# Will this change to a Trainium2 kernel pass its check?

The kernel runs 3 model parts in a row (starcoder3, gmlpb, pe) on the 8 cores of one Trainium2 chip. It is written with Tile and Bass and kept as a source tree under src/, which a build step joins into one file. The check builds it, runs it in the instruction-level simulator with the race detector on, and compares the outputs with a reference. The source before the change passes.

## The change

~~~diff
--- a/src/common/norm.py
+++ b/src/common/norm.py
@@ -1,22 +1,22 @@
 from src.common.kit import BF, F32, I32, ALU, AX, EPS
 SEED, C0, C1 = float(0x5F1FFFF9), 1.68191391, 0.703952253
-def rsqrt(s, v, y, t, w, ready=()):
+def rsqrt(s, v, y, t, ready=()):
     d = s.dve
     d.wait(*ready)
     chain = lambda ins: d.wait(d.mark(ins))
-    chain(d.e.tensor_scalar(v, v, EPS, None, ALU.add))
+    chain(d.e.tensor_scalar(v, v, 0.0, EPS, ALU.max, ALU.add))
     chain(d.e.tensor_scalar(t.bitcast(I32), v.bitcast(I32), 1, None, ALU.logical_shift_right))
     chain(d.e.tensor_scalar(y.bitcast(I32), t.bitcast(I32), -1.0, SEED, ALU.mult, ALU.add))
     for c0, c1 in ((C0, C1), (1.5, 0.5)):
         chain(d.e.tensor_tensor(t, y, v, ALU.mult))
         chain(d.e.scalar_tensor_tensor(t, t, -c1, y, ALU.mult, ALU.mult))
         chain(d.e.scalar_tensor_tensor(y, t, c0, y, ALU.add, ALU.mult))
-def rsqrt1(s, v, y, t, w, sign=1.0):
+def rsqrt1(s, v, y, t, w):
     d = s.dve
     chain = lambda ins: d.wait(d.mark(ins))
-    d.e.tensor_scalar(w[:, 0:1], v, -C1 * sign, -C1 * EPS, ALU.mult, ALU.add)
-    d.e.tensor_scalar(w[:, 1:2], v, -0.5 * sign, -0.5 * EPS, ALU.mult, ALU.add)
-    chain(d.e.tensor_scalar(v, v, sign, EPS, ALU.mult, ALU.add))
+    d.e.tensor_scalar(w[:, 0:1], v, -C1, -C1 * EPS, ALU.mult, ALU.add)
+    d.e.tensor_scalar(w[:, 1:2], v, -0.5, -0.5 * EPS, ALU.mult, ALU.add)
+    chain(d.e.tensor_scalar(v, v, EPS, None, ALU.add))
     chain(d.e.tensor_scalar(t.bitcast(I32), v.bitcast(I32), 1, None, ALU.logical_shift_right))
     chain(d.e.tensor_scalar(y.bitcast(I32), t.bitcast(I32), -1.0, SEED, ALU.mult, ALU.add))
     for i, c0 in enumerate((C0, 1.5)):
@@ -29,16 +29,17 @@
     chain(d.e.tensor_reduce(c[:, 0:2], got.rearrange("p R t -> p t R"), AX.X, ALU.add))
     chain(d.e.tensor_scalar(c[:, 0:2], c[:, 0:2], 1.0 / width, None, ALU.mult))
     chain(d.e.scalar_tensor_tensor(c[:, 2:3], c[:, 0:1], c[:, 0:1], c[:, 1:2], ALU.mult, ALU.subtract))
-    rsqrt1(s, c[:, 2:3], c[:, 3:4], c[:, 4:5], c[:, 5:7], -1.0)
+    chain(d.e.tensor_scalar(c[:, 2:3], c[:, 2:3], -1.0, 0.0, ALU.mult, ALU.max))
+    rsqrt1(s, c[:, 2:3], c[:, 3:4], c[:, 4:5], c[:, 5:7])
 def finish(s, got, tot, small, n, width, arrived):
     d = s.dve
     d.wait(arrived)
     d.wait(d.mark(d.e.tensor_reduce(tot, got.rearrange("p R i t -> p i t R"), AX.X, ALU.add)))
     d.wait(d.mark(d.e.tensor_scalar(tot, tot, 1.0 / width, None, ALU.mult)))
-    var, y, t, w = (small[:, i, :n] for i in range(4))
+    var, y, t = (small[:, i, :n] for i in range(3))
     d.wait(d.mark(d.e.tensor_tensor(t, tot[:, :, 0], tot[:, :, 0], ALU.mult)))
     m = d.mark(d.e.tensor_tensor(var, tot[:, :, 1], t, ALU.subtract))
-    rsqrt(s, var, y, t, w, [m])
+    rsqrt(s, var, y, t, [m])
 def spread(s, vals, hilo, rows, out, rings):
     dve, pe, act, tiles = s.dve, s.pe, s.act, vals.shape[1]
     dve.wait(dve.mark(dve.e.tensor_copy(hilo[:, :, :, 0], vals)))
--- a/src/pe/enter.py
+++ b/src/pe/enter.py
@@ -15,7 +15,7 @@
     dve.wait(dve.mark(last))
     for t in range(TILES):
         last = dve.e.bn_aggr(s.eln[:, t, 6:8], s.eln[:, t, 0:6])
-    norm.rsqrt(s, s.eln[:, :, 7], s.esmall[:, 0], s.esmall[:, 1], s.esmall[:, 2], [dve.mark(last)])
+    norm.rsqrt(s, s.eln[:, :, 7], s.esmall[:, 0], s.esmall[:, 1], [dve.mark(last)])
     banks = [r.take(pe) for r in rings]
     for t in range(TILES):
         slot, xn = s.exn.take(dve)
--- a/src/pe/plan.py
+++ b/src/pe/plan.py
@@ -37,7 +37,7 @@
     s.espread = region(s, "A", 17408).take("espread", [128, 2, T], F32)
     s.egb, s.egw, s.evals = q.take("egb", [128, 8, 2]), q.take("egw", [128, 4, 2], F32), q.take("evals", [128, TILES, 2], F32)
     s.ehilo, s.erows = q.take("ehilo", [128, TILES, 2, 2]), region(s, "A", 14336).take("erows", [2, 2, T])
-    s.esmall, s.eln = q.take("esmall", [128, 4, TILES], F32), q.take("eln", [128, TILES, 8], F32)
+    s.esmall, s.eln = q.take("esmall", [128, 3, TILES], F32), q.take("eln", [128, TILES, 8], F32)
 def load_early(s, after):
     st, ins = s.stream, s.ins
     s.m["etab"] = [st.load(r, ins[N + n].rearrange("(p t) w -> p t w", p=128), after) for n, r in zip(("cos", "sin"), s.eraw)]
--- a/src/star/first.py
+++ b/src/star/first.py
@@ -54,8 +54,8 @@
     dve, act, sm = s.dve, s.act, s.ln_small[:, t]
     dve.wait(s.m["ln_sums"])
     dve.wait(dve.mark(dve.e.tensor_scalar(sm[:, 36:38], sm[:, 40:42], 1.0 / D, None, ALU.mult)))
-    minus_var = dve.mark(dve.e.scalar_tensor_tensor(sm[:, 42:43], sm[:, 36:37], sm[:, 36:37], sm[:, 37:38], ALU.mult, ALU.subtract))
-    act.wait(minus_var)
+    dve.wait(dve.mark(dve.e.scalar_tensor_tensor(sm[:, 42:43], sm[:, 36:37], sm[:, 36:37], sm[:, 37:38], ALU.mult, ALU.subtract)))
+    act.wait(dve.mark(dve.e.tensor_scalar(sm[:, 42:43], sm[:, 42:43], 0.0, None, ALU.min)))
     s.m["ln_sd", t] = act.mark(act.e.activation(sm[:, 38:39], sm[:, 42:43], ACT.Sqrt, bias=s.eps, scale=-1.0))
 def normalise(s, t):
     dve, (i, x, _), sm = s.dve, s.m["x"][t], s.ln_small[:, t]
~~~

## Review

The diff drops parameter w from norm.rsqrt and sign from rsqrt1, and shrinks esmall from four rows to three. Which lines of src/ call rsqrt, rsqrt1, finish, or name esmall, and does any call still pass the old arguments?

~~~text
$ grep -rnE 'rsqrt|norm\.|finish\(|small|import.*norm' src
src/pe/order.py:17:    big, small = B(1, 2), B(3, 4)
src/pe/order.py:20:    qkv.evacuate(s, "w_k", k, big, small)
src/pe/order.py:22:    qkv.evacuate(s, "w_q", q, big, small)
src/pe/order.py:23:    qkv.evacuate(s, "w_v", v, big, small)
src/pe/order.py:29:            attend.finish(s, u - 1)
src/pe/order.py:31:            qkv.turn_v(s, small)
src/pe/plan.py:40:    s.esmall, s.eln = q.take("esmall", [128, 4, TILES], F32), q.take("eln", [128, TILES, 8], F32)
src/pe/enter.py:1:from src.common import norm
src/pe/enter.py:18:    norm.rsqrt(s, s.eln[:, :, 7], s.esmall[:, 0], s.esmall[:, 1], s.esmall[:, 2], [dve.mark(last)])
src/pe/enter.py:22:        mark = dve.mark(dve.e.tensor_scalar(xn, s.all1[:, t], s.eln[:, t, 6:7], s.esmall[:, 0, t : t + 1], ALU.subtract, ALU.mult))
src/pe/attend.py:13:def finish(s, u):
src/pe/attend.py:14:    s.m["ep", u] = softmax.finish(s, s.m["estarted", u], s.e_soft)
src/pe/out.py:1:from src.common import norm
src/pe/out.py:57:    norm.finish(s, s.egot_st, s.etot, s.esmall, TILES, D, s.m["est"])
src/pe/out.py:58:    mean, rstd, vals = s.etot[:, :, 0], s.esmall[:, 1], s.evals
src/pe/out.py:61:    s.m["spread"] = norm.spread(s, vals, s.ehilo, s.erows, s.espread, rings)
src/schedule.py:11:from src.star import attend, down, first, norm2, out, qkv, up
src/schedule.py:26:            finish(s, done)
src/schedule.py:51:def finish(s, done):
src/common/norm.py:3:def rsqrt(s, v, y, t, w, ready=()):
src/common/norm.py:14:def rsqrt1(s, v, y, t, w, sign=1.0):
src/common/norm.py:32:    rsqrt1(s, c[:, 2:3], c[:, 3:4], c[:, 4:5], c[:, 5:7], -1.0)
src/common/norm.py:33:def finish(s, got, tot, small, n, width, arrived):
src/common/norm.py:38:    var, y, t, w = (small[:, i, :n] for i in range(4))
src/common/norm.py:41:    rsqrt(s, var, y, t, w, [m])
src/common/softmax.py:21:def finish(s, started, r):
src/gmlp/enter.py:1:from src.common import norm
src/gmlp/enter.py:11:    norm.rsqrt1(s, sm[:P, 7:8], sm[:P, 8:9], sm[:P, 9:10], sm[:P, 10:12])
src/gmlp/enter.py:55:    norm.rsqrt1(s, sm[64:, 7:8], sm[64:, 8:9], sm[64:, 9:10], sm[64:, 10:12])
src/star/first.py:14:    s.ln_small = s.early.take("ln_small", [128, TILES, 44], F32)
src/star/first.py:37:    dve, act, (_, x, loaded), sm = s.dve, s.act, s.m["x"][t], s.ln_small[:, t]
src/star/first.py:46:    act, (_, x, loaded), sm = s.act, s.m["x"][t], s.ln_small[:, t]
src/star/first.py:50:    act, (_, x, _), sm = s.act, s.m["x"][t], s.ln_small[:, t]
src/star/first.py:54:    dve, act, sm = s.dve, s.act, s.ln_small[:, t]
src/star/first.py:61:    dve, (i, x, _), sm = s.dve, s.m["x"][t], s.ln_small[:, t]
src/star/norm2.py:1:from src.common import norm
src/star/norm2.py:20:    norm.finish1(s, s.norm_got[t], c, D, s.m["stats", t])
src/star/order.py:6:from src.star import attend, down, first, norm2, out, qkv, up
src/star/order.py:12:    _small_loads(s)
src/star/order.py:84:def _small_loads(s):
(43 lines in all)
~~~

The grep found rsqrt called at pe/enter.py 18 and norm.py 41, both edited; rsqrt1 at norm.py 32 with -1.0, and at gmlp/enter.py 11 and 55 without sign; esmall at plan.py 40, enter.py and out.py. In norm.py, what uses w, and how does each step wait on DVE around finish1, finish and spread?

~~~text
$ cat -n src/common/norm.py | sed -n '1,70p'
1	from src.common.kit import BF, F32, I32, ALU, AX, EPS
2	SEED, C0, C1 = float(0x5F1FFFF9), 1.68191391, 0.703952253
3	def rsqrt(s, v, y, t, w, ready=()):
4	    d = s.dve
5	    d.wait(*ready)
6	    chain = lambda ins: d.wait(d.mark(ins))
7	    chain(d.e.tensor_scalar(v, v, EPS, None, ALU.add))
8	    chain(d.e.tensor_scalar(t.bitcast(I32), v.bitcast(I32), 1, None, ALU.logical_shift_right))
9	    chain(d.e.tensor_scalar(y.bitcast(I32), t.bitcast(I32), -1.0, SEED, ALU.mult, ALU.add))
10	    for c0, c1 in ((C0, C1), (1.5, 0.5)):
11	        chain(d.e.tensor_tensor(t, y, v, ALU.mult))
12	        chain(d.e.scalar_tensor_tensor(t, t, -c1, y, ALU.mult, ALU.mult))
13	        chain(d.e.scalar_tensor_tensor(y, t, c0, y, ALU.add, ALU.mult))
14	def rsqrt1(s, v, y, t, w, sign=1.0):
15	    d = s.dve
16	    chain = lambda ins: d.wait(d.mark(ins))
17	    d.e.tensor_scalar(w[:, 0:1], v, -C1 * sign, -C1 * EPS, ALU.mult, ALU.add)
18	    d.e.tensor_scalar(w[:, 1:2], v, -0.5 * sign, -0.5 * EPS, ALU.mult, ALU.add)
19	    chain(d.e.tensor_scalar(v, v, sign, EPS, ALU.mult, ALU.add))
20	    chain(d.e.tensor_scalar(t.bitcast(I32), v.bitcast(I32), 1, None, ALU.logical_shift_right))
21	    chain(d.e.tensor_scalar(y.bitcast(I32), t.bitcast(I32), -1.0, SEED, ALU.mult, ALU.add))
22	    for i, c0 in enumerate((C0, 1.5)):
23	        chain(d.e.tensor_scalar(t, y, w[:, i : i + 1], y, ALU.mult, ALU.mult))
24	        chain(d.e.scalar_tensor_tensor(y, t, c0, y, ALU.add, ALU.mult))
25	def finish1(s, got, c, width, arrived):
26	    d = s.dve
27	    d.wait(arrived)
28	    chain = lambda ins: d.wait(d.mark(ins))
29	    chain(d.e.tensor_reduce(c[:, 0:2], got.rearrange("p R t -> p t R"), AX.X, ALU.add))
30	    chain(d.e.tensor_scalar(c[:, 0:2], c[:, 0:2], 1.0 / width, None, ALU.mult))
31	    chain(d.e.scalar_tensor_tensor(c[:, 2:3], c[:, 0:1], c[:, 0:1], c[:, 1:2], ALU.mult, ALU.subtract))
32	    rsqrt1(s, c[:, 2:3], c[:, 3:4], c[:, 4:5], c[:, 5:7], -1.0)
33	def finish(s, got, tot, small, n, width, arrived):
34	    d = s.dve
35	    d.wait(arrived)
36	    d.wait(d.mark(d.e.tensor_reduce(tot, got.rearrange("p R i t -> p i t R"), AX.X, ALU.add)))
37	    d.wait(d.mark(d.e.tensor_scalar(tot, tot, 1.0 / width, None, ALU.mult)))
38	    var, y, t, w = (small[:, i, :n] for i in range(4))
39	    d.wait(d.mark(d.e.tensor_tensor(t, tot[:, :, 0], tot[:, :, 0], ALU.mult)))
40	    m = d.mark(d.e.tensor_tensor(var, tot[:, :, 1], t, ALU.subtract))
41	    rsqrt(s, var, y, t, w, [m])
42	def spread(s, vals, hilo, rows, out, rings):
43	    dve, pe, act, tiles = s.dve, s.pe, s.act, vals.shape[1]
44	    dve.wait(dve.mark(dve.e.tensor_copy(hilo[:, :, :, 0], vals)))
45	    split = dve.mark(dve.e.tensor_tensor(hilo[:, :, :, 1], vals, hilo[:, :, :, 0], ALU.subtract))
46	    marks, n = [split, split], tiles * 128
47	    def evacuate(j, last, dst, src, b):
48	        clock = (dve, act)[j]
49	        clock.wait(pe.mark(last))
50	        marks[j] = clock.mark(clock.e.tensor_copy(dst, src) if clock is dve else clock.e.copy(dst, src))
51	        rings[j].give(b, marks[j])
52	    for j in range(2):
53	        b, ps = rings[j].take(pe)
54	        pe.wait(split)
55	        for t in range(tiles):
56	            last = pe.e.matmul(ps[:2, t * 128 : (t + 1) * 128], lhsT=hilo[:, t, j], rhs=s.c["ident"], start=True, stop=True)
57	        evacuate(j, last, rows[:, j], ps[:2, :n], b)
58	    for j in range(2):
59	        b, ps = rings[j].take(pe)
60	        pe.wait(marks[j])
61	        evacuate(j, pe.e.matmul(ps[:, :n], lhsT=s.c["ones"][:2, :], rhs=rows[:, j], start=True, stop=True), out[:, j], ps[:, :n], b)
62	    return marks
~~~

In norm.py rsqrt used w nowhere in lines 3-13, so that part loses nothing; finish1 gains one marked and waited DVE instruction. The diff cuts esmall in pe/plan.py 40, ahead of eln. What is q there, what is taken after eln, and what other tiles lie in that memory?

~~~text
$ cat -n src/pe/plan.py | sed -n '1,70p'
1	from src.common import softmax
2	from src.common.clock import Ring
3	from src.common.kit import F32, rows
4	from src.common.plan import region
5	from src.pe.config import N, T, D, TILES
6	def place(s):
7	    f, a, c, b = region(s, "F"), region(s, "A"), region(s, "C", 6144), region(s, "B")
8	    s.ew = {n: f.take("e" + n, [128, k, m]) for n, k, m in (("w_k", 8, 128), ("w_q", 8, 128), ("w_v", 8, 128), ("w_o", 8, 128), ("w_up", 8, 512), ("w_down", 4, D))}
9	    s.all1 = c.take("all1", [128, 4, 512])
10	    s.emixall = c.take("emixall", [128, 8, T])
11	    s.els = c.take("els", [128, 128])
12	    s.ehT, s.eh2, s.ex2s = a.take("ehT", [128, 8, T]), a.take("eh2", [128, 8, T]), a.take("ex2s", [48, 8, 128])
13	    s.eq, s.ek, s.evT = (a.take(n, [128, T]) for n in ("eq", "ek", "evT"))
14	    s.ev = a.take("ev", [128, TILES, 128])
15	    s.exn = Ring([a.take(f"exn{i}", [128, 512]) for i in range(3)])
16	    s.epT = Ring([a.take(f"epT{i}", [128, TILES, T]) for i in range(2)])
17	    s.e_soft = softmax.rings(a, "esm", T)
18	    s.emix, s.ehown = a.take("emix", [128, T]), a.take("ehown", [128, T])
19	    s.ex2, s.exown = a.take("ex2", [128, TILES, 128]), a.take("exown", [128, TILES, 128])
20	    s.ehid = a.take("ehid", [128, 4, T])
21	    s.ehn = Ring([a.take(f"ehn{i}", [128, 128]) for i in range(2)])
22	    s.ejunk = region(s, "F", 24 * 1024 + 1792).take("ejunk", [128, 128])
23	    s.epart, s.egot, s.y2 = b.take("epart", [128, TILES, D]), b.take("egot", [128, TILES, D]), b.take("y2", [48, D])
24	    s.elm = region(s, "E", 28672).take("elm", [48, D])
25	    s.ebo = region(s, "F", 24 * 1024 + 1536).take("ebo", [1, 128])
26	    s.all2 = s.nc.dram_tensor("all2", [T, D], s.y2.dtype)
27	    s.out1 = s.nc.dram_tensor("out1", [512, 512], s.y2.dtype)
28	    g = region(s, "G", 2304, 4864)
29	    s.ecos, s.esin = g.take("ecos", [128, T]), g.take("esin", [128, T])
30	    s.eraw = [g.take(f"eraw{i}", [128, TILES, 32]) for i in range(2)]
31	    q = region(s, "G", s.xown_byte, s.xown_byte + 4096)
32	    r = region(s, "G", s.xown_byte + 8192, s.q_byte)
33	    s.ewide = [r.take("ewide0", [128, TILES, 128]), region(s, "A", 30592).take("ewide1", [128, TILES, 128])]
34	    s.e_rope = [Ring([x.take(f"erope_{n}{i}", [128, T]) for i in range(2)]) for n, x in zip("sab", (q, q, r))]
35	    s.est, s.egot_st, s.etot = q.take("est", [128, TILES, 2], F32), q.take("egot_st", [128, 8, TILES, 2], F32), q.take("etot", [128, TILES, 2], F32)
36	    s.etmp = Ring([region(s, "A", 3072 * i).take(f"etmp{i}", [128, 2, T], F32) for i in range(2)])
37	    s.espread = region(s, "A", 17408).take("espread", [128, 2, T], F32)
38	    s.egb, s.egw, s.evals = q.take("egb", [128, 8, 2]), q.take("egw", [128, 4, 2], F32), q.take("evals", [128, TILES, 2], F32)
39	    s.ehilo, s.erows = q.take("ehilo", [128, TILES, 2, 2]), region(s, "A", 14336).take("erows", [2, 2, T])
40	    s.esmall, s.eln = q.take("esmall", [128, 4, TILES], F32), q.take("eln", [128, TILES, 8], F32)
41	def load_early(s, after):
42	    st, ins = s.stream, s.ins
43	    s.m["etab"] = [st.load(r, ins[N + n].rearrange("(p t) w -> p t w", p=128), after) for n, r in zip(("cos", "sin"), s.eraw)]
44	    s.m["ebo"] = st.load(s.ebo, ins[N + "b_o"].unsqueeze(0))
45	    s.m["ebd"] = st.load(s.rows_c[96:97, :], ins[N + "b_down"].unsqueeze(0))
46	def load(s, names, after):
47	    s.sp.wait(after)
48	    for n in names:
49	        s.m["e", n] = s.stream.slices(s.ew[n], rows(s.ins[N + n]), 8)
50	def load_scale(s, out, name, after):
51	    s.m["e" + name] = s.stream.load(out, s.ins[N + name].partition_broadcast(out.shape[0]), [after])
52	def store_y1(s):
53	    s.m["out1"] = s.stream.load(s.out1[:, :].rearrange("(i p) f -> p i f", p=128), s.all1, [s.m["all1", 0], s.m["all1", 3]])
~~~

plan.py 31-40 show q in region G at xown_byte; esmall and eln are its last takes, with q.take unread. Out.py 55-61 from the grep uses esmall rows again. Which rows are read there, after norm.finish with its changed rows?

~~~text
$ cat -n src/pe/out.py | sed -n '25,80p'
25	    s.m["est"] = s.exchange.gather("est", s.egot_st, s.est, "R p i t -> S p R i t", [s.m["ex2", t] for t in range(TILES)])
26	def send_residual(s):
27	    s.m["ex2s"] = s.exchange.scatter("ex2", s.ex2s, s.ex2, "R (S p) i f -> S (i p) R f", [s.m["ex2", t] for t in range(TILES)])
28	def send_x2(s, ring):
29	    pe, c = s.pe, s.vec_at[N + "g_m"]
30	    b, ps = ring.take(pe)
31	    pe.wait(*(s.m["ex2", t] for t in range(TILES)))
32	    for t in range(TILES):
33	        last = pe.e.transpose(half(ps)[:, t * 128 : (t + 1) * 128], s.ex2[:, t], s.c["ident"])
34	    done = pe.mark(last)
35	    s.dve.wait(done)
36	    gain = s.vec_cols[:, c : c + 8][:, s.ds(s.pid["dve"], 1)]
37	    mark = s.dve.mark(s.dve.e.tensor_scalar(s.ehown, half(ps)[:, :T], gain, None, ALU.mult))
38	    ring.give(b, mark)
39	    s.m["eh2"] = s.exchange.gather("eh", s.eh2, s.ehown, "R p t -> S p R t", [mark])
40	def weight_sums(s, ring):
41	    pe, dve, g = s.pe, s.dve, s.vec_at[N + "g_m"]
42	    both = s.vec_cols[:, g : g + 16].rearrange("p (v k) -> p k v", v=2)
43	    ready = dve.mark(dve.e.tensor_copy(s.egb, both))
44	    b, ps = ring.take(pe)
45	    pe.wait(ready, s.m["e", "w_up"])
46	    for m in range(4):
47	        for k in range(8):
48	            last = pe.e.matmul(ps[:, 2 * m : 2 * m + 2], lhsT=s.ew["w_up"][:, k, m * 128 : (m + 1) * 128], rhs=s.egb[:, k], start=k == 0, stop=k == 7)
49	    done = pe.mark(last)
50	    dve.wait(done)
51	    dve.wait(dve.mark(dve.e.tensor_copy(s.egw, ps[:, :8].rearrange("p (m v) -> p m v", m=4))))
52	    ring.give(b, (dve, dve.n))
53	    u = s.vec_at[N + "b_up"]
54	    s.m["egw"] = dve.mark(dve.e.tensor_tensor(s.egw[:, :, 1], s.egw[:, :, 1], s.vec_cols[:, u : u + 4], ALU.add))
55	def statistics(s, rings):
56	    dve = s.dve
57	    norm.finish(s, s.egot_st, s.etot, s.esmall, TILES, D, s.m["est"])
58	    mean, rstd, vals = s.etot[:, :, 0], s.esmall[:, 1], s.evals
59	    dve.e.tensor_copy(vals[:, :, 0], rstd)
60	    dve.wait(dve.mark(dve.e.scalar_tensor_tensor(vals[:, :, 1], mean, -1.0, rstd, ALU.mult, ALU.mult)))
61	    s.m["spread"] = norm.spread(s, vals, s.ehilo, s.erows, s.espread, rings)
~~~

Out.py 57-60 show statistics reading esmall[:, 1] as rstd, the y row that finish still binds as index 1, so no row is lost there. The first grep showed gmlp/enter.py 11 and 55 calling the edited rsqrt1. How are v and w written before those calls?

~~~text
$ cat -n src/gmlp/enter.py | sed -n '1,62p'
1	from src.common import norm
2	from src.common.banks import half
3	from src.common.kit import ALU, ACT
4	from src.common.vectors import col
5	from src.gmlp.config import N, P
6	def norm_in(s, b, x, ready):
7	    dve, sm = s.dve, s.gsm
8	    dve.wait(*ready)
9	    dve.wait(dve.mark(dve.e.bn_stats(sm[:P, 0:6], x)))
10	    dve.wait(dve.mark(dve.e.bn_aggr(sm[:P, 6:8], sm[:P, 0:6])))
11	    norm.rsqrt1(s, sm[:P, 7:8], sm[:P, 8:9], sm[:P, 9:10], sm[:P, 10:12])
12	    s.m["gxn"] = dve.mark(dve.e.tensor_scalar(s.gxn, x, sm[:P, 6:7], sm[:P, 8:9], ALU.subtract, ALU.mult))
13	def turn(s, b, ring):
14	    pe, marks = s.pe, []
15	    for clock, ks in ((s.dve, (0, 1)), (s.act, (2, 3))):
16	        i, ps = ring.take(pe)
17	        pe.wait(s.m["gxn"])
18	        for k in ks:
19	            last = pe.e.transpose(half(ps)[:, k * 64 : (k + 1) * 64], s.gxn[:, k * 128 : (k + 1) * 128], s.c["ident"][:P, :P])
20	        done = pe.mark(last)
21	        clock.wait(done)
22	        for k in ks:
23	            out, src, g, c = s.ghT[:, k], half(ps)[:, k * 64 : (k + 1) * 64], col(s, N + f"g_a{b}", k), col(s, N + f"b_a{b}", k)
24	            ins = clock.e.activation(out, src, ACT.Identity, bias=c, scale=g) if clock is s.act else clock.e.tensor_scalar(out, src, g, c, ALU.mult, ALU.add)
25	            mark = clock.mark(ins)
26	        ring.give(i, mark)
27	        marks.append(mark)
28	    s.m["ghT"] = marks
29	def project(s, b, ring):
30	    pe, act, dve, sm = s.pe, s.act, s.dve, s.gsm
31	    rows, ones = s.bin_rows[b], s.c["ones"]
32	    for j in range(3):
33	        i, ps = ring.take(pe)
34	        pe.wait(s.m["ghT"], s.m["win", b], s.m["bin", b])
35	        for k in range(4):
36	            for h in (0, 1):
37	                c = h * 1536 + j * 512
38	                pe.e.matmul(ps[64 * h : 64 * h + 64, :], lhsT=s.ghT[:, k], rhs=s.win[b][:, k, c : c + 512], start=k == 0, stop=False)
39	        for h in (0, 1):
40	            c = h * 3 + j
41	            r = slice(32 * (c // 2), 32 * (c // 2) + 1)
42	            last = pe.e.matmul(ps[64 * h : 64 * h + 64, :], lhsT=ones[r, :P], rhs=rows[r, 512 * (c % 2) : 512 * (c % 2) + 512], start=False, stop=True)
43	        done = pe.mark(last)
44	        act.wait(done, *s.m.get("uv_free", []))
45	        g = act.mark(act.e.activation(s.uv[:, j * 512 : (j + 1) * 512], ps, ACT.Gelu_apprx_tanh))
46	        ring.give(i, g)
47	        dve.wait(g)
48	        last = dve.mark(dve.e.bn_stats(sm[64:, 12 + 6 * j : 18 + 6 * j], s.uv[64:, j * 512 : (j + 1) * 512]))
49	    s.m["gelu"] = g
50	    s.m["vstats"] = last
51	def send_side(s, b):
52	    dve, sm = s.dve, s.gsm
53	    dve.wait(s.m["vstats"])
54	    dve.wait(dve.mark(dve.e.bn_aggr(sm[64:, 6:8], sm[64:, 12:30].rearrange("p (a b) -> p a b", b=6))))
55	    norm.rsqrt1(s, sm[64:, 7:8], sm[64:, 8:9], sm[64:, 9:10], sm[64:, 10:12])
56	    v = s.uv[64:, :]
57	    done = dve.mark(dve.e.tensor_scalar(v, v, sm[64:, 6:7], sm[64:, 8:9], ALU.subtract, ALU.mult))
58	    s.m["sv"] = s.exchange.scatter(f"sv{b}", s.sv, v, "R (i p) (S f) -> S (R p) i f", [done], p=16)
59	    s.m["v_sent"] = s.exchange.read
~~~

The diff adds a DVE wait and a clamp in star/first.py 54-59, whose column sm[:, 42:43] the ACT square root reads. Which other lines of that file write or read columns 36-44, and what stands around the wait on ln_sums?

~~~text
$ cat -n src/star/first.py | sed -n '8,75p'
8	    s.x = Ring([f.take(f"xin{i}", [128, D]) for i in range(4)])
9	    s.wq = b.take("wq", [128, 24, 384])
10	    s.wk, s.wv = s.early.take("wk", [128, 24, 32]), s.early.take("wv", [128, 24, 32])
11	    s.hT = (d.take("hTa", [128, 24, 384]), d.take("hTb", [128, 24, 256]))
12	    s.ln_junk = region(s, "D", 18432).take("ln_junk", [128, D])
13	    s.gab = s.early.take("gab", [128, 2, 24], F32)
14	    s.ln_small = s.early.take("ln_small", [128, TILES, 44], F32)
15	def load_first(s):
16	    s.m["x"], s.m["wq"] = {}, []
17	    for t in range(3):
18	        _load_x(s, t)
19	    by_partition = lambda n: s.ins[N + n].rearrange("(p k) n -> p k n", p=128)
20	    s.m["wkv"] = [s.stream.load(t, by_partition(n)) for t, n in ((s.wk, "w_k"), (s.wv, "w_v"))]
21	    _load_wq(s, 0)
22	def load_rest(s):
23	    _load_x(s, 3)
24	    _load_wq(s, 1)
25	    _load_x(s, 4)
26	    _load_wq(s, 2)
27	    _load_wq(s, 3)
28	def _load_wq(s, g):
29	    k = slice(6 * g, 6 * g + 6)
30	    s.m["wq"] += [s.stream.load(s.wq[:, k], s.ins[N + "w_q"].rearrange("(p k) n -> p k n", p=128)[:, k])] * 6
31	def _load_x(s, t):
32	    i, slot, free = s.x.open()
33	    cuts = (0, D // 2, D) if t == 0 else (0, D)
34	    src = s.ins[N + "x"][t * 128 : (t + 1) * 128, :]
35	    s.m["x"][t] = (i, slot, [s.stream.load(slot[:, a:b], src[:, a:b], free) for a, b in zip(cuts, cuts[1:])])
36	def stats(s, t):
37	    dve, act, (_, x, loaded), sm = s.dve, s.act, s.m["x"][t], s.ln_small[:, t]
38	    for k in range(6):
39	        dve.wait(loaded[-1] if k > 2 else loaded[0])
40	        last = dve.e.bn_stats(sm[:, 6 * k : 6 * k + 6], x[:, k * 512 : (k + 1) * 512])
41	    dve.wait(dve.mark(last))
42	    mv = dve.mark(dve.e.bn_aggr(sm[:, 36:38], sm[:, 0:36].rearrange("p (a b) -> p a b", b=6)))
43	    act.wait(mv, s.m["eps"])
44	    s.m["ln_sd", t] = act.mark(act.e.activation(sm[:, 38:39], sm[:, 37:38], ACT.Sqrt, bias=s.eps, scale=1.0))
45	def sum_on_act(s, t):
46	    act, (_, x, loaded), sm = s.act, s.m["x"][t], s.ln_small[:, t]
47	    act.wait(*loaded)
48	    s.m["ln_sum"] = act.mark(act.e.activation(s.ln_junk, x, ACT.Copy, accum_out=sm[:, 40:41]))
49	def squares_on_act(s, t):
50	    act, (_, x, _), sm = s.act, s.m["x"][t], s.ln_small[:, t]
51	    act.wait(s.m["ln_sum"])
52	    s.m["ln_sums"] = act.mark(act.e.activation(s.ln_junk, x, ACT.Square, accum_out=sm[:, 41:42]))
53	def stats_from_sums(s, t):
54	    dve, act, sm = s.dve, s.act, s.ln_small[:, t]
55	    dve.wait(s.m["ln_sums"])
56	    dve.wait(dve.mark(dve.e.tensor_scalar(sm[:, 36:38], sm[:, 40:42], 1.0 / D, None, ALU.mult)))
57	    minus_var = dve.mark(dve.e.scalar_tensor_tensor(sm[:, 42:43], sm[:, 36:37], sm[:, 36:37], sm[:, 37:38], ALU.mult, ALU.subtract))
58	    act.wait(minus_var)
59	    s.m["ln_sd", t] = act.mark(act.e.activation(sm[:, 38:39], sm[:, 42:43], ACT.Sqrt, bias=s.eps, scale=-1.0))
60	def normalise(s, t):
61	    dve, (i, x, _), sm = s.dve, s.m["x"][t], s.ln_small[:, t]
62	    dve.wait(s.m["ln_sd", t])
63	    dve.wait(dve.mark(dve.e.reciprocal(sm[:, 39:40], sm[:, 38:39])))
64	    for piece in range(3):
65	        c = x[:, piece * 1024 : (piece + 1) * 1024]
66	        s.m["xn", t] = dve.mark(dve.e.tensor_scalar(c, c, sm[:, 36:37], sm[:, 39:40], ALU.subtract, ALU.mult))
67	def turn(s, t, ring):
68	    i, x, _ = s.m["x"][t]
69	    x, s.m["turned", t] = x.rearrange("p (q k) -> p k q", k=24), []
70	    for piece in range(3):
71	        b, ps = ring.take(s.pe)
72	        s.pe.wait(s.m["xn", t], s.m["ident"])
73	        for k in range(8):
74	            last = s.pe.e.transpose(half(ps)[:, k * 128 : (k + 1) * 128], x[:, piece * 8 + k], s.c["ident"])
75	        s.m["turned", t].append((ring, b, ps, s.pe.mark(last)))
~~~

gmlp/enter.py 11 and 55 pass a bn_aggr variance with default sign; first.py 42-66 name column 42 as written by DVE and read by ACT behind a mark. Still open are eln's bytes. What do TILES and T amount to, and which takes lie in region G at xown_byte?

~~~text
$ grep -rnE 'xown_byte|q_byte|"G"|def region|def take|def at|^(N|T|TILES|P|D)\b.*=|\beln\b|align|ecos|def open|def give|def mark|def wait|class Region' src
src/pe/config.py:1:N = "pe_"
src/pe/config.py:2:T, D, TILES = 384, 1024, 3
src/pe/plan.py:28:    g = region(s, "G", 2304, 4864)
src/pe/plan.py:29:    s.ecos, s.esin = g.take("ecos", [128, T]), g.take("esin", [128, T])
src/pe/plan.py:31:    q = region(s, "G", s.xown_byte, s.xown_byte + 4096)
src/pe/plan.py:32:    r = region(s, "G", s.xown_byte + 8192, s.q_byte)
src/pe/plan.py:40:    s.esmall, s.eln = q.take("esmall", [128, 4, TILES], F32), q.take("eln", [128, TILES, 8], F32)
src/pe/enter.py:14:        last = dve.e.bn_stats(s.eln[:, t, 0:6], s.all1[:, t])
src/pe/enter.py:17:        last = dve.e.bn_aggr(s.eln[:, t, 6:8], s.eln[:, t, 0:6])
src/pe/enter.py:18:    norm.rsqrt(s, s.eln[:, :, 7], s.esmall[:, 0], s.esmall[:, 1], s.esmall[:, 2], [dve.mark(last)])
src/pe/enter.py:22:        mark = dve.mark(dve.e.tensor_scalar(xn, s.all1[:, t], s.eln[:, t, 6:7], s.esmall[:, 0, t : t + 1], ALU.subtract, ALU.mult))
src/pe/qkv.py:7:    s.m["etables"] = rope.tables(s, s.eraw, s.m["etab"], TILES, 32, False, s.ewide, ring, (s.ecos, s.esin))
src/pe/qkv.py:29:    done = rope.apply(s, s.c["rot_pair"], s.m["rot_pair"], q, mark, s.ecos, s.esin, s.m["etables"], out, rot_ring, s.e_rope[1:])
src/schedule.py:30:    g = s.g = region(s, "G")
src/schedule.py:44:    s.q_byte = g.at_ - g.first
src/common/clock.py:14:    def wait(self, *marks):
src/common/clock.py:25:    def mark(self, ins):
src/common/clock.py:30:    def take(self, clock):
src/common/clock.py:34:    def open(self):
src/common/clock.py:40:    def give(self, i, *marks):
src/common/arena.py:11:    def at(self, name, byte, shape, dtype=BF):
src/common/arena.py:21:class Region:
src/common/arena.py:24:    def take(self, name, shape, dtype=BF):
src/common/banks.py:11:    def take(self, clock):
src/common/banks.py:18:    def give(self, i, *marks):
src/common/plan.py:4:    "G": (0, 30),
src/common/plan.py:12:def region(s, span, first=0, last=None):
src/gmlp/config.py:1:N = "gmlpb_"
src/gmlp/config.py:2:P, D, GATE, OWN = 64, 512, 1536, 192
src/gmlp/plan.py:10:    old = region(s, "G", s.xown_byte)
src/star/down.py:13:    s.got = [region(s, "G", s.xown_byte).take("got0", [128, TILES, 512])]
src/star/config.py:1:N = "starcoder3_"
src/star/config.py:2:T, D = 640, 3072
src/star/config.py:3:TILES = 5
src/star/norm2.py:9:    t = region(s, "G", 2304, 2304 + 2560)
src/star/up.py:7:    q = region(s, "G", s.q_byte)
src/star/qkv.py:14:    s.x2s = region(s, "G", at).take("x2s", [80, 8, 384])
src/star/out.py:8:    s.xown_byte = g.at_ - g.first
~~~

That grep gave TILES 3 and T 384 in pe/config.py 2, Region.take at arena.py 24, and other tiles at G from xown_byte in gmlp/plan.py 10 and star/down.py 13. How does Region.take round and check bounds?

~~~text
$ grep -rnE '.*' src/common/arena.py
1:from src.common.kit import BF, F32, KB
2:SBUF_BYTES = 206 * KB
3:WIDTH = {BF: 2, F32: 4}
4:class Arena:
5:    def __init__(self, nc, stack):
6:        self.nc, self.placed, self.names = nc, [], set()
7:        self.start = (nc.sbuf_base + 31) // 32 * 32
8:        self.slab = stack.enter_context(nc.sbuf_tensor("slab", [128, SBUF_BYTES // 2], BF))
9:        assert nc.sbuf_base >= self.start + SBUF_BYTES
10:        self.banks = [stack.enter_context(nc.psum_tensor(f"bank{i}", [128, 512], F32)) for i in range(8)]
11:    def at(self, name, byte, shape, dtype=BF):
12:        n = WIDTH[dtype]
13:        for s in shape[1:]:
14:            n *= s
15:        assert byte % 32 == 0 and byte + n <= SBUF_BYTES, (name, byte, n)
16:        assert name not in self.names, name
17:        self.names.add(name)
18:        t = self.nc.alloc_sbuf_tensor_at(name, list(shape), dtype, offset=self.start + byte)
19:        self.placed.append(t)
20:        return t[tuple(slice(None) for _ in shape)]
21:class Region:
22:    def __init__(self, arena, first, last):
23:        self.arena, self.first, self.last, self.at_ = arena, first, last, first
24:    def take(self, name, shape, dtype=BF):
25:        n = WIDTH[dtype]
26:        for s in shape[1:]:
27:            n *= s
28:        t = self.arena.at(name, self.at_, shape, dtype)
29:        self.at_ += (n + 31) // 32 * 32
30:        assert self.at_ <= self.last, (name, self.at_, self.last)
31:        return t
32:    def reset(self):
33:        self.at_ = self.first
~~~

The printed arena lines show how bytes are handed out. gmlp/plan.py 10, named by the grep, opens a region at G from xown_byte as well. Which gmlp tiles are placed there, and do they share bytes with esmall and eln?

~~~text
$ cat -n src/gmlp/plan.py | sed -n '1,50p'
1	from src.common.kit import BF, F32, rows
2	from src.common.plan import region
3	from src.gmlp.config import N
4	def place(s):
5	    f, c, a = region(s, "F"), region(s, "C", 6144), region(s, "A")
6	    s.win = [f.take("win0", [128, 4, 3072]), a.take("win1", [128, 4, 3072])]
7	    s.wout = [c.take("wout0", [128, 12, 512]), a.take("wout1", [128, 12, 512])]
8	    d = region(s, "D")
9	    s.wpos_raw = d.take("wpos_raw", [128, 4, 512])
10	    old = region(s, "G", s.xown_byte)
11	    s.posT = [old.take(f"posT{b}", [128, 4, 512]) for b in (0, 1)]
12	    s.gX = d.take("gX", [64, 512], F32)
13	    s.gxn, s.ghT = d.take("gxn", [64, 512]), d.take("ghT", [128, 4, 64])
14	    s.uv = d.take("uv", [128, 1536])
15	    s.sv, s.mixed = d.take("sv", [128, 4, 192]), d.take("mixed", [128, 4, 192])
16	    s.gate, s.gpT = d.take("gate", [64, 8, 192]), d.take("gpT", [128, 12, 64])
17	    s.gs = [d.take(f"gs{b}", [128, 192]) for b in (0, 1)]
18	    s.bs = [d.take(f"bs{b}", [128, 192]) for b in (0, 1)]
19	    s.rows_a, s.rows_c = d.take("rows_a", [128, 1024]), region(s, "D", 28672).take("rows_c", [128, 1024])
20	    s.y1 = region(s, "D", 27648).take("y1", [64, 512])
21	    s.gsm, s.gtmp = d.take("gsm", [128, 48], F32), d.take("gtmp", [64, 512], F32)
22	    s.bin_rows, s.bout_rows = [s.rows_a, s.rows_c], [s.rows_a[96:97, :512], s.rows_a[96:97, 512:]]
23	def load_first(s, after):
24	    st, ins = s.stream, s.ins
25	    s.m["win", 0] = st.slices(s.win[0], rows(ins[N + "w_in0"]), 1, after)
26	    s.m["wout", 0] = st.slices(s.wout[0], rows(ins[N + "w_out0"]), 6)
27	def _rows(s, out, b):
28	    return [s.stream.load(out[32 * i : 32 * i + 1, :], b[i * 1024 : (i + 1) * 1024].unsqueeze(0)) for i in range(3)]
29	def load_second(s, up_over, quiet):
30	    st, ins = s.stream, s.ins
31	    s.sp.wait(*up_over)
32	    s.m["bin", 0] = _rows(s, s.rows_a, ins[N + "b_in0"])
33	    s.sp.wait(*quiet)
34	    s.m["wpos", 0] = st.load(s.wpos_raw, rows(ins[N + "w_pos0"]))
35	    s.m["bout"] = [st.load(s.bout_rows[b], ins[N + f"b_out{b}"].unsqueeze(0)) for b in (0, 1)]
36	    s.m["gsbs"] = []
37	    for b in (0, 1):
38	        s.m["gsbs"] += [st.load(s.gs[b], ins[N + f"g_s{b}"].partition_broadcast(128)), st.load(s.bs[b], ins[N + f"b_s{b}"].partition_broadcast(128))]
39	    load_win1(s, (0, 1), None)
40	def load_win1(s, ks, after):
41	    s.sp.wait(after)
42	    w = rows(s.ins[N + "w_in1"])
43	    for k in ks:
44	        s.m.setdefault(("win", 1), []).append(s.stream.load(s.win[1][:, k : k + 1], w[:, k : k + 1]))
45	def load_rest1(s):
46	    s.m["bin", 1] = _rows(s, s.rows_c, s.ins[N + "b_in1"])
47	    s.m["wpos", 1] = s.stream.load(s.wpos_raw, rows(s.ins[N + "w_pos1"]), s.m["pos_turned", 0])
48	    s.m["wout", 1] = s.stream.slices(s.wout[1], rows(s.ins[N + "w_out1"]), 6)
~~~

Arena 29 rounds each take to 32 bytes: esmall took 4*3*4=48, now 3*3*4=36, both rounding to 64, so eln stays put; gmlp/plan.py 10-11 puts posT0 at the same start, unchanged by the diff. How do clock.py mark and wait count, given the added DVE marks?

~~~text
$ cat -n src/common/clock.py | sed -n '1,50p'
1	class Count:
2	    def __init__(self, tc, name):
3	        self.name, self.sem, self.n = name, tc.alloc_semaphore(name), 0
4	    def add(self, ins, by=1):
5	        ins.then_inc(self.sem, by)
6	        return self.expect(by)
7	    def expect(self, by):
8	        self.n += by
9	        return (self, self.n)
10	class Clock(Count):
11	    def __init__(self, tc, engine, name):
12	        super().__init__(tc, name)
13	        self.e, self.seen = engine, {}
14	    def wait(self, *marks):
15	        for mark in marks:
16	            if mark is None:
17	                continue
18	            if isinstance(mark, list):
19	                self.wait(*mark)
20	                continue
21	            count, n = mark
22	            if self.seen.get(count.name, 0) < n:
23	                self.e.wait_ge(count.sem, n)
24	                self.seen[count.name] = n
25	    def mark(self, ins):
26	        return self.add(ins)
27	class Ring:
28	    def __init__(self, slots):
29	        self.slots, self.credit, self.n = slots, [[] for _ in slots], 0
30	    def take(self, clock):
31	        i, slot, marks = self.open()
32	        clock.wait(*marks)
33	        return i, slot
34	    def open(self):
35	        i = self.n % len(self.slots)
36	        self.n += 1
37	        marks, self.credit[i] = self.credit[i], None
38	        assert marks is not None, "the slot's last readers come later in the program"
39	        return i, self.slots[i], marks
40	    def give(self, i, *marks):
41	        self.credit[i] = [*(self.credit[i] or []), *marks]
~~~

The first grep showed norm2.py 20 calling finish1 on c with width D. How wide is c, which columns are read after finish1, and does any reader want the old negative sign in column 2?

~~~text
$ cat -n src/star/norm2.py | sed -n '1,50p'
1	from src.common import norm
2	from src.common.banks import half
3	from src.common.clock import Ring
4	from src.common.kit import F32, ALU
5	from src.common.plan import region
6	from src.common.vectors import col
7	from src.star.config import N, TILES, D
8	def place(s):
9	    t = region(s, "G", 2304, 2304 + 2560)
10	    s.norm_st = t.take("norm_st", [128, TILES, 2], F32)
11	    s.norm_got = [t.take(f"norm_got{i}", [128, 8, 2], F32) for i in range(TILES)]
12	    s.norm_c = [t.take(f"norm_c{i}", [128, 7], F32) for i in range(TILES)]
13	    s.hn = Ring([t.take(f"hn{i}", [128, 384]) for i in range(2)])
14	    s.hown = [s.g.take(f"hown{i}", [128, 3, 128]) for i in range(TILES)]
15	    s.h2 = region(s, "D").take("h2", [128, TILES, 8, 3, 128])
16	def send_stats(s, t):
17	    s.m["stats", t] = s.exchange.gather(f"st{t}", s.norm_got[t], s.norm_st[:, t], "R p t -> S p R t", [s.m["x2", t]])
18	def normalise(s, t):
19	    dve, c = s.dve, s.norm_c[t]
20	    norm.finish1(s, s.norm_got[t], c, D, s.m["stats", t])
21	    slot, hn = s.hn.take(dve)
22	    mark = dve.mark(dve.e.tensor_scalar(hn, s.x2[:, t], c[:, 0:1], c[:, 3:4], ALU.subtract, ALU.mult))
23	    s.m["hn", t] = (slot, hn, mark)
24	def turn(s, t, ring):
25	    pe = s.pe
26	    slot, hn, mark = s.m["hn", t]
27	    b, ps = ring.take(pe)
28	    pe.wait(mark)
29	    for m in range(3):
30	        last = pe.e.transpose(half(ps)[:, m * 128 : (m + 1) * 128], hn[:, m * 128 : (m + 1) * 128], s.c["ident"])
31	    done = pe.mark(last)
32	    s.hn.give(slot, done)
33	    s.dve.wait(done)
34	    for m in range(3):
35	        mark = s.dve.mark(s.dve.e.tensor_scalar(s.hown[t][:, m], half(ps)[:, m * 128 : (m + 1) * 128], col(s, N + "g_m", m), col(s, N + "b_m", m), ALU.mult, ALU.add))
36	    ring.give(b, mark)
37	    s.m["h2", t] = s.exchange.gather(f"h{t}", s.h2[:, t], s.hown[t], "R p h t -> S p R h t", [mark])
38	    s.m["h_read"] = [*s.m.get("h_read", []), s.exchange.read]
~~~

The diff puts ALU.max and ALU.min into tensor_scalar, with add or mult beside max. Does src/ already use these operators in tensor_scalar, and with which partner and which None or float scalars?

~~~text
$ grep -rnE 'ALU\.(max|min)|ALU =|ALU,|EPS\b|\bdve\.n\b|\bd\.n\b|minus_var|stats_from_sums' src
src/pe/mlp.py:2:from src.common.kit import ALU, ACT
src/pe/enter.py:3:from src.common.kit import ALU, ACT
src/pe/out.py:3:from src.common.kit import ALU, ACT
src/pe/out.py:52:    ring.give(b, (dve, dve.n))
src/common/norm.py:1:from src.common.kit import BF, F32, I32, ALU, AX, EPS
src/common/norm.py:7:    chain(d.e.tensor_scalar(v, v, EPS, None, ALU.add))
src/common/norm.py:17:    d.e.tensor_scalar(w[:, 0:1], v, -C1 * sign, -C1 * EPS, ALU.mult, ALU.add)
src/common/norm.py:18:    d.e.tensor_scalar(w[:, 1:2], v, -0.5 * sign, -0.5 * EPS, ALU.mult, ALU.add)
src/common/norm.py:19:    chain(d.e.tensor_scalar(v, v, sign, EPS, ALU.mult, ALU.add))
src/common/kit.py:3:ALU, ACT, AX = mybir.AluOpType, mybir.ActivationFunctionType, mybir.AxisListType
src/common/kit.py:4:EPS = 1e-5
src/common/softmax.py:3:from src.common.kit import BF, F32, ALU, ACT, AX
src/common/softmax.py:15:    m = dve.mark(dve.e.tensor_reduce(c[:, 0:1], ps[:, :n], AX.X, ALU.max, negate=True))
src/gmlp/order.py:41:    s.m["block1_over"] = [(s.pe, s.pe.n), (s.dve, s.dve.n), (s.act, s.act.n)]
src/gmlp/gate.py:2:from src.common.kit import ALU, ACT
src/gmlp/enter.py:3:from src.common.kit import ALU, ACT
src/star/down.py:2:from src.common.kit import ALU, rows
src/star/first.py:3:from src.common.kit import BF, F32, ALU, ACT
src/star/first.py:53:def stats_from_sums(s, t):
src/star/first.py:57:    minus_var = dve.mark(dve.e.scalar_tensor_tensor(sm[:, 42:43], sm[:, 36:37], sm[:, 36:37], sm[:, 37:38], ALU.mult, ALU.subtract))
src/star/first.py:58:    act.wait(minus_var)
src/star/order.py:29:    first.stats_from_sums(s, 2)
src/star/order.py:57:    s.m["rows_gone"] = [(s.dve, s.dve.n), (s.pe, s.pe.n)]
src/star/order.py:118:    attention_over = [(s.pe, s.pe.n), (s.dve, s.dve.n), (s.act, s.act.n), (s.pool, s.pool.n), *s.m["mix_read"]]
src/star/qkv.py:4:from src.common.kit import F32, ALU, ACT
src/star/out.py:2:from src.common.kit import ALU, ACT, rows
~~~

Clock lines show cumulative counts that a later mark only raises; norm2.py 12-22 show c seven wide and columns 0 and 3 read after finish1. The src/ grep shows ALU.max only in a tensor_reduce and ALU.min nowhere, so their use in tensor_scalar stays unread. Does the changed kernel pass the check?

## Verdict

1. The change clamps variances at zero before EPS is added, drops the scratch w of rsqrt and the sign of rsqrt1, and cuts esmall from four rows to three.
2. Memory: arena.py 29 rounds takes to 32 bytes. With TILES 3 in F32, esmall goes from 4*3*4=48 to 3*3*4=36 bytes; both take 64, so eln does not move. Rows 0 and 1 in pe/enter.py 18 and out.py 58 exist still; finish binds three rows, and w was read nowhere in norm.py 3-13. This hazard is closed.
3. Callers: the first grep shows rsqrt at enter.py 18 and norm.py 41, both edited; gmlp/enter.py 11 and 55 already pass no sign and a bn_aggr variance. This point is closed.
4. Order: before, ACT waited for the DVE mark on column 42 (first.py 57-58). Now DVE waits for that mark, clamps, and ACT waits for the clamp's mark. clock.py 4-24 keep cumulative counts, and DVE's wait is met by its own earlier instruction. In finish1 the clamp is chained. No wait is removed.
5. Values: finish1 turns minus variance into variance before rsqrt1, so w and v keep the right signs; norm2.py 22 reads columns 0 and 3. For min, scale -1.0 still gives the variance.
6. The weightiest open risk is a refusal of max or min in tensor_scalar, which no line read decides; acceptance is likely.

Forecast: passes.

## The check

~~~text
tile_stack_starcoder3_gmlpb_pe.py: 39 modules, 1758 lines
Relative error of output 0 in the simulator: 5.228e-03
Relative error of output 1 in the simulator: 7.738e-03
Relative error of output 2 in the simulator: 8.427e-03
1 passed
~~~

## What the pass rests on

The check passed, so max and min were accepted in tensor_scalar. The order that matters most is likely the clamp in stats_from_sums ahead of the ACT square root. In the changed first.py, do the clamp and ACT's wait stand on one line, and what reads column 42 next?

~~~text
$ cat -n src/star/first.py | sed -n '50,64p'
50	    act, (_, x, _), sm = s.act, s.m["x"][t], s.ln_small[:, t]
51	    act.wait(s.m["ln_sum"])
52	    s.m["ln_sums"] = act.mark(act.e.activation(s.ln_junk, x, ACT.Square, accum_out=sm[:, 41:42]))
53	def stats_from_sums(s, t):
54	    dve, act, sm = s.dve, s.act, s.ln_small[:, t]
55	    dve.wait(s.m["ln_sums"])
56	    dve.wait(dve.mark(dve.e.tensor_scalar(sm[:, 36:38], sm[:, 40:42], 1.0 / D, None, ALU.mult)))
57	    dve.wait(dve.mark(dve.e.scalar_tensor_tensor(sm[:, 42:43], sm[:, 36:37], sm[:, 36:37], sm[:, 37:38], ALU.mult, ALU.subtract)))
58	    act.wait(dve.mark(dve.e.tensor_scalar(sm[:, 42:43], sm[:, 42:43], 0.0, None, ALU.min)))
59	    s.m["ln_sd", t] = act.mark(act.e.activation(sm[:, 38:39], sm[:, 42:43], ACT.Sqrt, bias=s.eps, scale=-1.0))
60	def normalise(s, t):
61	    dve, (i, x, _), sm = s.dve, s.m["x"][t], s.ln_small[:, t]
62	    dve.wait(s.m["ln_sd", t])
63	    dve.wait(dve.mark(dve.e.reciprocal(sm[:, 39:40], sm[:, 38:39])))
64	    for piece in range(3):
~~~

The earlier grep showed star/order.py 29 calling stats_from_sums for tile 2. Around that call, does anything else make ACT wait for DVE between the clamp and the square root?

~~~text
$ cat -n src/star/order.py | sed -n '14,48p'
14	    vectors.load(s)
15	    consts.build(s)
16	    fold.build(s)
17	    s.turn_ring = B(5, 6, 7)
18	    first.stats(s, 0)
19	    first.sum_on_act(s, 2)
20	    first.normalise(s, 0)
21	    first.stats(s, 1)
22	    first.squares_on_act(s, 2)
23	    wide, A, D = B(4, 5, 6, 7, 0, 1, 2, 3), s.act, s.dve
24	    first.turn(s, 0, wide)
25	    first.load_rest(s)
26	    first.normalise(s, 1)
27	    first.turn(s, 1, wide)
28	    first.copy(s, 0, (D, D, D))
29	    first.stats_from_sums(s, 2)
30	    first.normalise(s, 2)
31	    first.turn(s, 2, wide)
32	    first.copy(s, 1, (A, A, A))
33	    first.copy(s, 2, (A, D, A))
34	    qkv.own_weights(s)
35	    first.widen_gain(s)
36	    first.gain(s, 0, s.act)
37	    accs = [B(j).take(s.pe) for j in range(4)]
38	    for k in range(24):
39	        qkv.chunk(s, 0, k, accs)
40	        if k == 0:
41	            first.stats(s, 3)
42	        if k == 4:
43	            first.normalise(s, 3)
44	            first.turn(s, 3, s.turn_ring)
45	            first.copy(s, 3, (A, A, A))
46	            first.stats(s, 4)
47	        if k == 12:
48	            first.normalise(s, 4)
~~~

How the race detector treats a read on one engine and a write on another still needs deciding. Where does lib/concourse raise or describe RaceCondition?

~~~text
$ grep -rnE 'RaceCondition|race_detect|detect_race' lib/concourse
(library or docs, not printed)
~~~

The first.py lines 58-59 showed no other ACT wait between the clamp and the square root, and the lib grep pointed to race_detector.pyi 41 for the race's name, without saying how it judges two engines. If ACT waits for the count just below the clamp's mark, does the race detector stop the run?

In star/first.py 58 ACT waits for the mark of the clamp, which is the last write of sm[:, 42:43], and line 59 then reads that column in the square root. The patch leaves the clamp and its mark in place but lets ACT wait for the mark before it, that of line 57. DVE's clamp and ACT's read of the same column then start from the same count with nothing ordering them, so the kernel should fail with a data race on ln_small.

~~~diff
--- a/src/star/first.py
+++ b/src/star/first.py
@@ -55,7 +55,8 @@
     dve.wait(s.m["ln_sums"])
     dve.wait(dve.mark(dve.e.tensor_scalar(sm[:, 36:38], sm[:, 40:42], 1.0 / D, None, ALU.mult)))
     dve.wait(dve.mark(dve.e.scalar_tensor_tensor(sm[:, 42:43], sm[:, 36:37], sm[:, 36:37], sm[:, 37:38], ALU.mult, ALU.subtract)))
-    act.wait(dve.mark(dve.e.tensor_scalar(sm[:, 42:43], sm[:, 42:43], 0.0, None, ALU.min)))
+    dve.mark(dve.e.tensor_scalar(sm[:, 42:43], sm[:, 42:43], 0.0, None, ALU.min))
+    act.wait((dve, dve.n - 1))
     s.m["ln_sd", t] = act.mark(act.e.activation(sm[:, 38:39], sm[:, 42:43], ACT.Sqrt, bias=s.eps, scale=-1.0))
 def normalise(s, t):
     dve, (i, x, _), sm = s.dve, s.m["x"][t], s.ln_small[:, t]
~~~

The build should succeed and the simulator should stop with RaceCondition on ln_small, likely naming the DVE clamp of line 58 and the ACT square root that reads column 42.

~~~text
tile_stack_starcoder3_gmlpb_pe.py: 39 modules, 1759 lines
E   concourse.bass_interp.WorkerRaceCondition: Worker process crashed during simulation: 1 (exit code 1), 2 (exit code 1), 3 (exit code 1), 4 (exit code 1), 5 (exit code 1), 6 (exit code 1), 7 (exit code 1), 8 (exit code 1)
E   Worker 1 raised bass_rust.RaceCondition: Single-core race (core 0)
E   READ(timed_kernel/ln_small_133) without proper synchronization with prior op WRITE(timed_kernel/ln_small_133) which is DVE instruction #29, but this READ is only synchronized with DVE instructions through #28.
E   Prior Instruction I-508 : DVE TensorScalarPtr wait:S[dve]>=18 out=[dt.float32@timed_kernel/ln_small_133_set+130:[[220, 128], [1, 1]]] in=[dt.float32@timed_kernel/ln_small_133_set+130:[[220, 128], [1, 1]], 0] op0=AluOpType.min reverse0=False op1=AluOpType.bypass reverse1=False apply_transpose=False is_tensor_scalar_addr=False is_scalar_tensor_tensor=False is_tensor_tensor_scan=False negate_second_output=False  update:S[dve]++1 layer=timed_kernel
E   Current Instruction I-510 : ACT Activation wait:S[dve]>=18 out=[dt.float32@timed_kernel/ln_small_133_set+126:[[220, 128], [1, 1]]] in=[dt.float32@timed_kernel/ln_small_133_set+130:[[220, 128], [1, 1]], dt.float32@timed_kernel/eps_114_set:[[1, 128], [1, 1]], -1, 0] func=ActivationFunctionType.Sqrt  update:S[act]++1 layer=timed_kernel
E   Prior WRITE AP: PhysicalAccessPattern(ap=[[220, 128], [1, 1]], offset=130, dtype=dt.float32, dynamic_ap_info=None, memref='timed_kernel/ln_small_133', memsetref='timed_kernel/ln_small_133_set', shape_register=None, bass_ap=None)
E   Current READ AP: PhysicalAccessPattern(ap=[[220, 128], [1, 1]], offset=130, dtype=dt.float32, dynamic_ap_info=None, memref='timed_kernel/ln_small_133', memsetref='timed_kernel/ln_small_133_set', shape_register=None, bass_ap=None)
E   Shadow view of prior WRITE:190
E   Shadow view of current READ:190
E   Prior Instruction Traceback:
E     File "test_sim_stack_starcoder3_gmlpb_pe.py", line 1161, in test_tile_stack_starcoder3_gmlpb_pe
E       _rtest()
E     File "test_sim_stack_starcoder3_gmlpb_pe.py", line 867, in test_tile_stack_starcoder3_gmlpb_pe
E       _ret = tile_stack_starcoder3_gmlpb_pe_kernel(tc, ins, outs)
E     File "src/main.py:17, in tile_stack_starcoder3_gmlpb_pe_kernel
E       schedule__run(tc, {k: whole(v) for k, v in ins.items()}, [whole(o) for o in outs])
E     File "src/schedule.py:22, in schedule__run
E       star_order__front(s)
E     File "src/star/order.py:29, in star_order__front
E       star_first__stats_from_sums(s, 2)
E     File "src/star/first.py:58, in star_first__stats_from_sums
E       dve.mark(dve.e.tensor_scalar(sm[:, 42:43], sm[:, 42:43], 0.0, None, common_kit__ALU.min))
E   Current Instruction Traceback:
E     File "test_sim_stack_starcoder3_gmlpb_pe.py", line 1161, in test_tile_stack_starcoder3_gmlpb_pe
E       _rtest()
E     File "test_sim_stack_starcoder3_gmlpb_pe.py", line 867, in test_tile_stack_starcoder3_gmlpb_pe
E       _ret = tile_stack_starcoder3_gmlpb_pe_kernel(tc, ins, outs)
E     File "src/main.py:17, in tile_stack_starcoder3_gmlpb_pe_kernel
E       schedule__run(tc, {k: whole(v) for k, v in ins.items()}, [whole(o) for o in outs])
E     File "src/schedule.py:22, in schedule__run
E       star_order__front(s)
E     File "src/star/order.py:29, in star_order__front
E       star_first__stats_from_sums(s, 2)
E     File "src/star/first.py:60, in star_first__stats_from_sums
E       s.m["ln_sd", t] = act.mark(act.e.activation(sm[:, 38:39], sm[:, 42:43], common_kit__ACT.Sqrt, bias=s.eps, scale=-1.0))
E   caused by RuntimeError: in instruction I-510: OpDebugInfo(OpDebugInfoData { op_name: None, tensorizer_id: None, filename: Some("tile_stack_starcoder3_gmlpb_pe.py"), lineno: Some(733), bass_funcname: Some("star_first__stats_from_sums"), kernel_name: Some("test_tile_stack_starcoder3_gmlpb_pe:timed_kernel"), 
E   (The other workers' errors are in this exception's `raised`, and on stderr.)
1 failed
~~~

## Why

In star/first.py the changed stats_from_sums writes column 42 of ln_small twice on DVE, and ACT waits on the dve semaphore for the mark of the second write, the clamp, before its square root reads the column. The passing run agrees with this. The broken run isolates that wait: with ACT waiting one count lower, at 18, RaceCondition named the clamp and that read.

The smaller esmall leaves eln in place, because arena.py line 29 rounds both 48 and 36 bytes up to 64. In finish1, minus variance is negated before rsqrt1, which no longer takes a sign. No run isolates these two points.

In these runs, ACT's square root of column 42 held when its dve wait reached the mark of the column's last DVE write, and failed when it stopped one mark short.

Read before the verdict: src/common/norm.py:1-70, src/pe/plan.py:1-70, src/pe/out.py:25-80, src/gmlp/enter.py:1-62, src/star/first.py:8-75, src/gmlp/plan.py:1-50, src/common/clock.py:1-50, src/star/norm2.py:1-50.
